# Will this change to a Trainium2 kernel pass its check?

The kernel runs 3 model parts in a row (siglip, confl, internlm) on the 8 cores of one Trainium2 chip. It is written with Tile and Bass and kept as a source tree under src/, which a build step joins into one file. The check builds it, runs it in the instruction-level simulator with the race detector on, and compares the outputs with a reference. The source before the change passes.

## The change

~~~diff
--- a/src/common/attention.py
+++ b/src/common/attention.py
@@ -24,18 +24,18 @@
     v.drain()
     v.tensor_scalar(P, P, sm[:, 2:3], None, ALU.mult).then_inc(s.at_p, 1)
 def turn(nc, a, s, n, i):
-    t, P, ps = nc.tensor, a["P"][:, i % 3, :], a.b16(5 + i % 2, 512)
+    t, P, ps = nc.tensor, a["P"][:, i % 3, :], a.f32(5 + i % 2)
     t.wait_ge(s.at_p, n + i + 1)
     if n + i > 1:
         t.wait_ge(s.at_c, n + i - 1)
     for c in range(4):
-        x = t.transpose(ps[:, c * 128 : c * 128 + 128], P[:, c * 128 : c * 128 + 128], a["ident"][:, :])
+        x = t.matmul(ps[:, c * 128 : c * 128 + 128], P[:, c * 128 : c * 128 + 128], a["ident"][:, :], start=True, stop=True, skip_group_check=True)
     x.then_inc(s.at_t, 1)
 def keep(nc, a, s, n, i):
     nc.scalar.wait_ge(s.at_t, n + i + 1)
     if n + i > 1:
         nc.scalar.wait_ge(s.at_v, n + i - 1)
-    nc.scalar.copy(a["PT"][:, i % 2, :], a.b16(5 + i % 2, 512)).then_inc(s.at_c, 1)
+    nc.scalar.copy(a["PT"][:, i % 2, :], a.f32(5 + i % 2)).then_inc(s.at_c, 1)
 def region(a, i, dh, rows):
     lo = rows * (i % 2)
     return a.bank[PV[i // 4][i % 2]][lo : lo + dh, 0:256]
--- a/src/common/consts.py
+++ b/src/common/consts.py
@@ -7,8 +7,6 @@
     p.memset(ident[:, :], 1.0)
     p.drain()
     p.affine_select(ident[:, :], ident[:, :], [[-1, 128]], ALU.is_equal, 0.0, base=0, channel_multiplier=1).then_inc(s.con_pool, 1)
-    v.memset(a["rowS"][:, :], 0.0).then_inc(s.con_rows, 1)
-    v.memset(a["rowC"][:, :], 0.0).then_inc(s.con_rows, 1)
     for i, value in enumerate((0.0, 1e-06, 0.0, 1e-05)):
         v.memset(a["eps"][:, i : i + 1], value)
     v.memset(sel[:, :, :], 0.0)
--- a/src/common/plan.py
+++ b/src/common/plan.py
@@ -14,7 +14,7 @@
 def tables():
     yield chain(0, 2176, ("ident", [128, 128], BF), ("sel", [128, 2, 32], BF), ("gsum", [128, 128], F), ("selg", [4, 128], BF), ("perm", [128, 128], BF),
                 ("fold", [128, 32], F), ("ident32", [128, 128], F), ("eps", [128, 4], F))
-    yield chain(2176, 11072, ("colS", [128, 48], BF), ("colC", [128, 96], BF), ("rowS", [128, 128], BF), ("rowC", [128, 128], BF), ("vecS", [128, 64], F), ("vecC", [128, 128], F),
+    yield chain(2176, 11072, ("colS", [128, 18], BF), ("vecS", [128, 64], F), ("vecC", [128, 128], F),
                 ("brow", [4, 8, 288], BF), ("gout", [128, 2, 256], F), ("qkvb", [128, 6], F))
     yield chain(11072, 22528, ("xown", [128, 2, 288], F), ("xn0", [128, 288], BF), ("xn1", [128, 288], BF), ("tmp0", [128, 288], F), ("tmp1", [128, 288], F),
                 ("xt0", [128, 288], BF), ("xt1", [128, 288], BF), ("hsend0", [128, 288], BF), ("hsend1", [128, 288], BF), ("st", [128, 2, 6], F),
@@ -39,4 +39,6 @@
                 ("cw_pw1", [128, 2, 8, 128], BF), ("cw_pw2", [128, 1, 1024], BF), ("cw_f2up", [128, 8, 512], BF), ("cw_f2down", [128, 4, 1024], BF))
     yield chain(128480, 144864, ("iw_qkv", [128, 16, 512], BF))
     yield chain(175584, SLAB, ("kTc", [128, 128, 128], BF), ("ics", [128, 2, 64], BF))
+    yield chain(175584, SLAB, ("rowC", [1, 14336], BF))
+    yield chain(144864, 175584, ("rowS", [1, 5632], BF))
 
--- a/src/common/sems.py
+++ b/src/common/sems.py
@@ -1,6 +1,6 @@
 LOCAL = """up_pe up_act dn_pe dn_act dn_dve
 at_s at_m at_e at_p at_t at_c at_v at_x
-con_pool con_dve con_rows fin fin1 fin2 res_in vec_in2 n1_dve n1_pe n1_evd n1_act qk_pe qk_dve qk_act v_pe v_act v_dve res_pe res_act
+con_pool con_dve col_act fin fin1 fin2 res_in vec_in2 n1_dve n1_pe n1_evd n1_act qk_pe qk_dve qk_act v_pe v_act v_dve res_pe res_act
 vec_in cst_dve cst_pool vec_pe vec_dve rot_pe rot_dve rot_act tab_pe tab_dve
 glu_pe glu_act glu_dve cv_pe cv_dve cv_tr cv_act
 sent kt_pe kt_act il_pe il_dve il_act fold_dve il_fold fold_pe fold_w hand_pe y_dve""".split()
--- a/src/common/vectors.py
+++ b/src/common/vectors.py
@@ -3,32 +3,34 @@
 ALU = mybir.AluOpType
 class Vectors:
     def __init__(self):
-        self.width, self.nrows, self.col, self.loads, self.rows = 0, 0, {}, [], {}
-    def columns(self, name, ap, parts=128):
-        k = ap.shape[0] // parts
-        self.col[name] = self.width
-        self.loads.append((False, slice(0, parts), slice(self.width, self.width + k), ap.rearrange("(p k) -> p k", p=parts)))
-        self.width += k
-    def row(self, name, ap):
-        n, w = ap.shape
-        self.rows[name] = self.nrows
-        self.loads.append((True, slice(self.nrows, self.nrows + n), slice(0, w), ap))
-        self.nrows += n
-    def close(self):
-        self.col |= {n: self.width + r for n, r in self.rows.items()}
-def load(eng, vec, cols, rows, sem):
-    for turned, p, f, ap in vec.loads:
-        eng.dma_start(out=(rows if turned else cols)[p, f], in_=ap).then_inc(sem, 16)
-def finish(nc, a, vec, cols, rows, out, bank, loaded, pe, dve, gains=()):
-    v, ps, n, w = nc.vector, a.b16(bank, 128), vec.nrows, vec.width
-    nc.tensor.wait_ge(*loaded)
-    nc.tensor.transpose(ps[:, 0:n], rows[0:n, :], a["ident"][0:n, 0:n]).then_inc(pe[0], 1)
-    v.wait_ge(*loaded)
-    v.tensor_copy(out[:, 0:w], cols[:, 0:w])
-    v.wait_ge(pe[0], pe[1] + 1)
-    x = v.tensor_copy(out[:, w : w + n], ps[:, 0:n])
+        self.n, self.w, self.col, self.loads, self.cuts = 0, 0, {}, [], []
+    def add(self, name, ap, k=1, blocks=1):
+        n = ap.shape[0]
+        self.col[name] = self.w
+        self.loads.append((self.n, n, ap))
+        for b in range(blocks):
+            m = n // blocks
+            for c in range(k):
+                self.cuts.append((self.w, self.n + b * m + c, m // k, k))
+                self.w += 1
+        self.n += n
+def load(eng, vec, row, sem):
+    for lo, n, ap in vec.loads:
+        eng.dma_start(out=row[:, lo : lo + n], in_=ap.rearrange("(r n) -> r n", r=1)).then_inc(sem, 16)
+def columns(nc, a, vec, row, ps, loaded, sem, part=slice(None)):
+    t, one = nc.tensor, a["ident"][0:1, 0:1]
+    if not part.start:
+        t.matmul(ps, a["ident"][:, :], a["sel"][:, 0, 16:17].broadcast_to([128, vec.w]), start=True, stop=True, skip_group_check=True)
+    t.wait_ge(*loaded)
+    for w, lo, n, k in vec.cuts[part]:
+        x = t.matmul(ps[0:n, w : w + 1], row[:, lo : lo + (n - 1) * k + 1 : k], one, start=True, stop=True, skip_group_check=True)
+    x.then_inc(sem, 1)
+def keep(nc, vec, ps, out, ready, sem, gains=()):
+    v = nc.vector
+    v.wait_ge(*ready)
+    x = v.tensor_copy(out[:, 0 : vec.w], ps)
     v.drain()
     for lo, hi in gains:
         x = v.tensor_scalar(out[:, lo:hi], out[:, lo:hi], FACTOR, None, ALU.mult)
-    x.then_inc(dve[0], 1)
+    x.then_inc(sem, 1)
 
--- a/src/confl/plan.py
+++ b/src/confl/plan.py
@@ -4,13 +4,15 @@
 GAINS = ("g_f1", "g_a", "g_c", "g_f2")
 def vectors(vec, ins, pid):
     g = lambda n: ins[f"confl_{n}"]
-    for n in GAINS + ("b_f1", "b_a", "b_c", "b_f2", "b_f1up", "b_f2up"):
-        vec.columns(n, g(n))
+    for n in GAINS + ("b_f1", "b_a", "b_c", "b_f2"):
+        vec.add(n, g(n), 8)
+    for n in ("b_f1up", "b_f2up"):
+        vec.add(n, g(n), 4)
     for n in ("b_q", "b_k", "b_v", "g_dw", "b_dw"):
-        vec.row(n, g(n).rearrange("(h e) -> h e", h=1))
+        vec.add(n, g(n))
     for i, n in enumerate(("b_u", "b_gate")):
-        vec.row(n, g("b_pw1")[bass.ds(pid * 128 + 1024 * i, 128)].rearrange("(h e) -> h e", h=1))
-    vec.row("taps", g("taps"))
+        vec.add(n, g("b_pw1")[bass.ds(pid * 128 + 1024 * i, 128)])
+    vec.add("taps", g("taps").rearrange("j c -> (j c)"), 1, 15)
 def rows(w, k):
     return w.rearrange("(p c) n -> p c n", c=k)
 def load(nc, a, stream, ins, pid):
@@ -23,7 +25,7 @@
         put(WQ + i, a["cw_qkv"][:, i, :, :], rows(g(f"w_{n}"), 8))
     put(WO, a["cw_o"][:, :, :], rows(g("w_o"), 1))
     for i, n in enumerate(("cos", "sin")):
-        put(COS + i, a["cs"][:, i, :, :], g(n).rearrange("(t p) e -> p t e", p=128))
+        put(COS + i, a["cs"][:, i, :, :], g(n).rearrange("(p t) e -> p t e", t=4))
     row("b_f1down")
     row("b_o")
     for i in range(2):
--- a/src/confl/tables.py
+++ b/src/confl/tables.py
@@ -31,8 +31,8 @@
         x = t.matmul(a.f32(4)[:, i * 256 : i * 256 + 256], a["selg"][:, :], a["brow"][:, 6 + i, 0:256], start=True, stop=True, skip_group_check=True)
     x.then_inc(s.tab_pe, 1)
     v.wait_ge(s.tab_pe, 2)
-    v.tensor_copy(a["cosT"][:, :], a.b16(7)[:, 0:512])
-    v.tensor_copy(a["sinT"][:, :], a.b16(7)[:, 512:1024])
+    for i, dst in enumerate((a["cosT"], a["sinT"])):
+        v.tensor_copy(dst[:, :].rearrange("e (p t) -> e t p", t=4), a.b16(7)[:, 512 * i : 512 * i + 512].rearrange("e (t p) -> e t p", t=4))
     v.tensor_scalar(a["gout"][:, 0, :], a.f32(4, 256), FACTOR, None, ALU.mult)
     v.tensor_copy(a["gout"][:, 1, :], a.f32(4)[:, 256:512]).then_inc(s.tab_dve, 1)
 
--- a/src/internlm/keys.py
+++ b/src/internlm/keys.py
@@ -7,9 +7,9 @@
         ps, n = a.b16(banks[i]), 2 * c + i
         if n > 1:
             t.wait_ge(s.kt_act, n - 1)
-        for b in range(GROUP):
-            x = t.transpose(ps[:, b * 128 : b * 128 + 128], a["kTc"][:, GROUP * n + b, :], a["ident"][:, :])
+        for i_s in range(GROUP):
+            x = t.transpose(ps[:, i_s * 128 : i_s * 128 + 128], a["kTc"][:, GROUP * n + i_s, :], a["ident"][:, :])
         x.then_inc(s.kt_pe, 1)
         nc.scalar.wait_ge(s.kt_pe, n + 1)
-        nc.scalar.copy(a["kTc"][:, GROUP * n : GROUP * n + GROUP, :].rearrange("p b s -> p (b s)"), ps).then_inc(s.kt_act, 1)
+        nc.scalar.copy(a["kTc"][:, GROUP * n : GROUP * n + GROUP, :].rearrange("p s b -> p (s b)"), ps).then_inc(s.kt_act, 1)
 
--- a/src/internlm/plan.py
+++ b/src/internlm/plan.py
@@ -1,14 +1,13 @@
 KEYS = 32
-VALS = KEYS + 8
-W = VALS + 2
-VALS2 = W + 6
-WO, ICOS, ISIN = range(VALS2 + 2, VALS2 + 5)
+W = KEYS + 8
+VALS = W + 6
+WO, ICOS, ISIN = range(W + 8, W + 11)
+VALS2 = W + 11
 KB, VB = 16, 32
 def vectors(vec, ins):
-    for i in range(2):
-        vec.columns(f"ilm_g{i}", ins["internlm_g_a"][1024 * i : 1024 * i + 1024])
+    vec.add("ilm_g", ins["internlm_g_a"], 8, 2)
 def keys(nc, a, stream, ins):
-    src = ins["internlm_k_past"].rearrange("b k s e -> s (b k) e")
+    src = ins["internlm_k_past"].rearrange("b k s e -> b (k s) e")
     for c in range(8):
         stream.load(nc.sync, KEYS + c, a["kTc"][:, KB * c : KB * c + KB, :], src[:, KB * c : KB * c + KB, :])
 def values(nc, a, stream, ins, part):
--- a/src/internlm/scores.py
+++ b/src/internlm/scores.py
@@ -9,7 +9,7 @@
     t.wait_ge(s.il_dve, 4)
     t.wait_ge(s.kt_act, 16)
     for b in range(B):
-        x = t.matmul(out[:, b, :], a["kTc"][:, b, :], a["qI"][:, b, :], start=b == 0, stop=b == B - 1, skip_group_check=True)
+        x = t.matmul(out[:, b, :], a["kTc"][:, :, b], a["qI"][:, b, :], start=b == 0, stop=b == B - 1, skip_group_check=True)
     x.then_inc(s.il_pe, 1)
     nc.scalar.wait_ge(s.il_pe, 4)
     nc.scalar.copy(a["sT"][:, :], ps).then_inc(s.il_act, 1)
--- a/src/schedule.py
+++ b/src/schedule.py
@@ -19,55 +19,57 @@
 LATER = "y2 mixI y1_0 hI it1 it2 rot vN snew qb qI sT im isum iP iPb idiag iPT".split()
 def prologue(nc, a, s, stream, ins, vs, vc):
     splan.vectors(vs, ins)
+    vectors.load(nc.gpsimd, vs, a["rowS"], s.vec_in)
     splan.load(nc, a, stream, ins)
-    nc.scalar.wait_ge(s.con_rows, 1)
-    vectors.load(nc.scalar, vs, a["colS"], a["rowS"], s.vec_in)
     consts.make(nc, a, s)
     pid = nc.sync.partition_id()
     entry.residual_load(nc, a, s, ins, pid)
     splan.load_rest(nc, a, stream, ins)
     cplan.vectors(vc, ins, pid)
     iplan.vectors(vc, ins)
-    vc.close()
+    vectors.load(nc.sync, vc, a["rowC"], s.vec_in2)
+    nc.sync.wait_ge(s.vec_dve, 1)
     cplan.load(nc, a, stream, ins, pid)
-    nc.sync.wait_ge(s.con_rows, 2)
-    vectors.load(nc.sync, vc, a["colC"], a["rowC"], s.vec_in2)
+    nc.sync.wait_ge(s.vec_pe, 3)
     iplan.keys(nc, a, stream, ins)
     nc.tensor.wait_ge(s.con_dve, 1)
-    warm(nc, a, 20, 4)
+    ps, pc = a.bank[7][:, 0 : vs.w], a.bank[7][:, 64 : 64 + vc.w]
+    vectors.columns(nc, a, vs, a["rowS"], ps, (s.vec_in, 16 * len(vs.loads)), s.vec_pe, slice(0, 18))
+    nc.scalar.wait_ge(s.vec_pe, 1)
+    nc.scalar.copy(a["colS"][:, :], a.f32(7, 18)).then_inc(s.col_act, 1)
+    nc.tensor.wait_ge(s.col_act, 1)
+    vectors.columns(nc, a, vs, a["rowS"], ps, (s.vec_in, 16 * len(vs.loads)), s.vec_pe, slice(18, None))
+    vectors.columns(nc, a, vc, a["rowC"], pc, (s.vec_in2, 16 * len(vc.loads)), s.vec_pe)
 def later_loads(nc, a, s, stream, ins):
-    nc.sync.wait_ge(s.v_pe, 4)
-    iplan.values(nc, a, stream, ins, 0)
     nc.sync.wait_ge(s.gat[1], 48)
     iplan.weights(nc, a, stream, ins)
+    iplan.values(nc, a, stream, ins, 0)
+    iplan.last(nc, a, stream, ins)
+    nc.sync.wait_ge(s.gat[1], 96)
     iplan.values(nc, a, stream, ins, 1)
-    iplan.last(nc, a, stream, ins)
 def blocks(nc, a, s, stream, vs, vc, full):
     S, C = (lambda n: a["vecS"][:, vs.col[n] :]), (lambda n: a["vecC"][:, vc.col[n] :])
     C1 = lambda n: C(n)[:, 0:1]
-    raw = lambda n: a["colS"][:, vs.col[n] : vs.col[n] + 9]
     key = lambda c: keys.chunk(nc, a, s, stream, c, (4, 7))
     got = lambda h, k, row, factor: chain.collect(nc, a, s, h, k, cplan.ROW[row][1], factor, stream.at(cplan.ROW[row][0]))
     take = lambda h: chain.handover(nc, a, s, h, 1, 288, stream.at(splan.BD))
     go = lambda h, k, n: chain.settle(nc, a, s, h, k, C(f"g_{n}"), C(f"b_{n}"))
-    loaded, g = (s.vec_in, 16 * len(vs.loads)), vs.col["g_m"]
+    g = vs.col["g_m"]
+    gains = [(vc.col[n], vc.col[n] + w) for n, w in (("g_f1", 32), ("ilm_g", 16), ("g_dw", 1))]
     def finish():
-        vectors.finish(nc, a, vs, a["colS"], a["rowS"], a["vecS"], 7, loaded, (s.vec_pe, 0), (s.vec_dve, 0), ((g, g + 9),))
-        nc.scalar.wait_ge(s.vec_dve, 1)
-        nc.vector.wait_ge(s.vec_dve, 1)
-        nc.tensor.wait_ge(s.vec_dve, 1)
-    siglip.start(nc, a, s, stream, loaded, raw("b_a"), raw("g_a"), S("b_q"), finish)
+        vectors.keep(nc, vs, a.bank[7][:, 0 : vs.w], a["vecS"], (s.vec_pe, 2), s.vec_dve, ((g, g + 9),))
+        vectors.keep(nc, vc, a.bank[7][:, 64 : 64 + vc.w], a["vecC"], (s.vec_pe, 3), s.vec_dve, gains)
+        nc.scalar.wait_ge(s.vec_dve, 2)
+        nc.tensor.wait_ge(s.vec_dve, 2)
+    siglip.start(nc, a, s, stream, S("b_q"), finish)
     siglip.mixes(nc, a, s, stream, S("g_m"), S("b_m"))
     nc.tensor.wait_ge(s.at_x, 4)
     key(0)
     up_bias = a["vecS"][:, vs.col["b_up"] : vs.col["b_up"] + 4], S("b_up_t")
     siglip.up(nc, a, s, stream, 0, up_bias)
-    gains = [(vc.col[n], vc.col[n] + 8) for n in cplan.GAINS + ("ilm_g0", "ilm_g1")] + [(vc.col["g_dw"], vc.col["g_dw"] + 1)]
     nc.tensor.wait_ge(s.kt_act, 2)
-    vectors.finish(nc, a, vc, a["colC"], a["rowC"], a["vecC"], 4, (s.vec_in2, 16 * len(vc.loads)), (s.vec_pe, 1), (s.vec_dve, 1), gains)
     tables.expand(nc, a, s, stream, C("taps"))
     siglip.down(nc, a, s, stream, 0)
-    nc.tensor.wait_ge(s.vec_dve, 2)
     tables.turn(nc, a, s, stream)
     siglip.up(nc, a, s, stream, 1, up_bias)
     take(0)
@@ -100,9 +102,9 @@
     for h in range(2):
         conv.glu(nc, a, s, stream, h, 4, C1)
     nc.tensor.wait_ge(s.kt_act, 6)
-    iqkv.fold(nc, a, s, stream, C("ilm_g0"), 0)
+    iqkv.fold(nc, a, s, stream, C("ilm_g"), 0)
     conv.taps(nc, a, s)
-    iqkv.fold(nc, a, s, stream, C("ilm_g1"), 1)
+    iqkv.fold(nc, a, s, stream, C("ilm_g")[:, 8:], 1)
     warm(nc, a, 20, 2)
     conv.norm(nc, a, s, C1)
     for h in range(2):
--- a/src/siglip/layer.py
+++ b/src/siglip/layer.py
@@ -3,17 +3,15 @@
 from src.siglip import entry, plan, qkv
 from src.siglip.config import D, DH, FF, K, W
 ACT = mybir.ActivationFunctionType
-def start(nc, a, s, stream, loaded, bias, gain, rows, finish):
-    nc.tensor.wait_ge(*loaded)
-    qkv.fold(nc, a, s, stream, bias)
+def start(nc, a, s, stream, rows, finish):
+    qkv.fold(nc, a, s, stream)
     entry.residual(nc, a, s)
     for pair in range(2):
         for j in range(2):
             entry.statistics(nc, a, 2 * pair + j, stream.at(plan.X0 + 2 * pair + j))
         entry.normalize(nc, a, s, pair)
         if pair == 0:
-            nc.vector.wait_ge(*loaded)
-            qkv.scale(nc, a, s, gain)
+            qkv.scale(nc, a, s)
         for j in range(2):
             entry.turn(nc, a, s, 2 * pair + j)
             entry.keep(nc, a, s, 2 * pair + j)
--- a/src/siglip/plan.py
+++ b/src/siglip/plan.py
@@ -1,14 +1,13 @@
-from src.siglip.config import DH, QKV
+from src.siglip.config import DH
 X0, X1, X2, X3, WQ, WK, WV, WO, UP, DOWN, DOWN_T, BO, BD = range(13)
 def vectors(vec, ins):
     g = lambda n: ins[f"siglip_{n}"]
-    for n in ("g_a", "b_a", "g_m", "b_m"):
-        vec.columns(n, g(n))
-    vec.columns("b_up", g("b_up")[0:512])
+    for n in ("b_a", "g_a", "g_m", "b_m"):
+        vec.add(n, g(n), 9)
     for n in ("b_q", "b_k", "b_v"):
-        vec.row(n, g(n).rearrange("(h e) -> h e", e=DH))
-    vec.row("b_up_t", g("b_up")[512:538].rearrange("(h e) -> h e", h=1))
-    vec.close()
+        vec.add(n, g(n), 1, 2)
+    vec.add("b_up", g("b_up")[0:512], 4)
+    vec.add("b_up_t", g("b_up")[512:538])
 def rows(w, k):
     return w.rearrange("(p c) n -> p c n", c=k)
 def load(nc, a, stream, ins):
@@ -16,8 +15,8 @@
     x = g("x").rearrange("(t p) n -> p t n", p=128)
     for t, eng in enumerate((nc.sync, nc.scalar, nc.sync, nc.scalar)):
         stream.load(eng, X0 + t, a["xnat"][:, t, :], x[:, t, :])
-    for i, n in enumerate(("w_q", "w_k", "w_v")):
-        stream.load(nc.sync, WQ + i, a["sw_qkv"][:, i, :, :], rows(g(n), 9))
+    for i, (n, eng) in enumerate((("w_q", nc.sync), ("w_k", nc.scalar), ("w_v", nc.sync))):
+        stream.load(eng, WQ + i, a["sw_qkv"][:, i, :, :], rows(g(n), 9))
 def load_rest(nc, a, stream, ins):
     g = lambda n: ins[f"siglip_{n}"]
     put = lambda i, out, in_: stream.load(nc.sync, i, out, in_)
--- a/src/siglip/qkv.py
+++ b/src/siglip/qkv.py
@@ -4,8 +4,9 @@
 ALU = mybir.AluOpType
 ACT = mybir.ActivationFunctionType
 BANKS = (4, 7, 5, 6)
-def fold(nc, a, s, stream, bias):
-    t, w, ps = nc.tensor, a["sw_qkv"], a.f32(4, 6)
+def fold(nc, a, s, stream):
+    t, w, ps, bias = nc.tensor, a["sw_qkv"], a.f32(4, 6), a["colS"][:, 0:9]
+    t.wait_ge(s.col_act, 1)
     for i in range(3):
         t.wait_ge(*stream.at(plan.WQ + i))
         for hd in range(HEADS):
@@ -13,8 +14,9 @@
             for c in range(K):
                 x = t.matmul(out, w[:, i, c, hd * DH : hd * DH + DH], bias[:, c : c + 1], start=c == 0, stop=c == K - 1, skip_group_check=True)
         x.then_inc(s.fold_pe, 1)
-def scale(nc, a, s, gain):
-    w = a["sw_qkv"]
+def scale(nc, a, s):
+    w, gain = a["sw_qkv"], a["colS"][:, 9:18]
+    nc.vector.wait_ge(s.col_act, 1)
     for i in range(3):
         nc.vector.wait_ge(s.fold_pe, i + 1)
         nc.vector.tensor_tensor(w[:, i, :, :], w[:, i, :, :], gain.unsqueeze(2).broadcast_to([128, K, QKV]), ALU.mult).then_inc(s.fold_w, 1)
~~~

## Review

The diff rewrites the prologue of src/schedule.py, where vector rows now load into rowS and rowC and the tensor engine fills bank 7 before the first fold. This look asks what the prologue and blocks contain around those hunks, and in which order the engines meet the loads, the waits and bank 7.

~~~text
$ cat -n src/schedule.py | sed -n '1,80p'
1	from concourse import mybir
2	from src.common import consts, outputs, plan, vectors
3	from src.common.arena import Arena
4	from src.common.sems import Sems
5	from src.common.stream import Stream
6	from src.common.warm import warm
7	from src.confl import attn, chain, conv, ff, tables
8	from src.confl import plan as cplan
9	from src.confl import qkv as cqkv
10	from src.internlm import keys, mix, scores, spread
11	from src.internlm import plan as iplan
12	from src.internlm import qkv as iqkv
13	from src.siglip import entry
14	from src.siglip import layer as siglip
15	from src.siglip import plan as splan
16	BF = mybir.dt.bfloat16
17	TAIL = "hI it1 it2 rot vN snew qb qI sT im isum iP iPb idiag iPT hall1 ident ident32 ics iw_qkv kTc xown recv0 sel selg brow st mv tot nw gout gsum eps y1_0 y1_1"
18	LAST = "vN idiag iPT vC0 vC1 mixI iw_o part0 recv0 perm y1_1 sel y2"
19	LATER = "y2 mixI y1_0 hI it1 it2 rot vN snew qb qI sT im isum iP iPb idiag iPT".split()
20	def prologue(nc, a, s, stream, ins, vs, vc):
21	    splan.vectors(vs, ins)
22	    splan.load(nc, a, stream, ins)
23	    nc.scalar.wait_ge(s.con_rows, 1)
24	    vectors.load(nc.scalar, vs, a["colS"], a["rowS"], s.vec_in)
25	    consts.make(nc, a, s)
26	    pid = nc.sync.partition_id()
27	    entry.residual_load(nc, a, s, ins, pid)
28	    splan.load_rest(nc, a, stream, ins)
29	    cplan.vectors(vc, ins, pid)
30	    iplan.vectors(vc, ins)
31	    vc.close()
32	    cplan.load(nc, a, stream, ins, pid)
33	    nc.sync.wait_ge(s.con_rows, 2)
34	    vectors.load(nc.sync, vc, a["colC"], a["rowC"], s.vec_in2)
35	    iplan.keys(nc, a, stream, ins)
36	    nc.tensor.wait_ge(s.con_dve, 1)
37	    warm(nc, a, 20, 4)
38	def later_loads(nc, a, s, stream, ins):
39	    nc.sync.wait_ge(s.v_pe, 4)
40	    iplan.values(nc, a, stream, ins, 0)
41	    nc.sync.wait_ge(s.gat[1], 48)
42	    iplan.weights(nc, a, stream, ins)
43	    iplan.values(nc, a, stream, ins, 1)
44	    iplan.last(nc, a, stream, ins)
45	def blocks(nc, a, s, stream, vs, vc, full):
46	    S, C = (lambda n: a["vecS"][:, vs.col[n] :]), (lambda n: a["vecC"][:, vc.col[n] :])
47	    C1 = lambda n: C(n)[:, 0:1]
48	    raw = lambda n: a["colS"][:, vs.col[n] : vs.col[n] + 9]
49	    key = lambda c: keys.chunk(nc, a, s, stream, c, (4, 7))
50	    got = lambda h, k, row, factor: chain.collect(nc, a, s, h, k, cplan.ROW[row][1], factor, stream.at(cplan.ROW[row][0]))
51	    take = lambda h: chain.handover(nc, a, s, h, 1, 288, stream.at(splan.BD))
52	    go = lambda h, k, n: chain.settle(nc, a, s, h, k, C(f"g_{n}"), C(f"b_{n}"))
53	    loaded, g = (s.vec_in, 16 * len(vs.loads)), vs.col["g_m"]
54	    def finish():
55	        vectors.finish(nc, a, vs, a["colS"], a["rowS"], a["vecS"], 7, loaded, (s.vec_pe, 0), (s.vec_dve, 0), ((g, g + 9),))
56	        nc.scalar.wait_ge(s.vec_dve, 1)
57	        nc.vector.wait_ge(s.vec_dve, 1)
58	        nc.tensor.wait_ge(s.vec_dve, 1)
59	    siglip.start(nc, a, s, stream, loaded, raw("b_a"), raw("g_a"), S("b_q"), finish)
60	    siglip.mixes(nc, a, s, stream, S("g_m"), S("b_m"))
61	    nc.tensor.wait_ge(s.at_x, 4)
62	    key(0)
63	    up_bias = a["vecS"][:, vs.col["b_up"] : vs.col["b_up"] + 4], S("b_up_t")
64	    siglip.up(nc, a, s, stream, 0, up_bias)
65	    gains = [(vc.col[n], vc.col[n] + 8) for n in cplan.GAINS + ("ilm_g0", "ilm_g1")] + [(vc.col["g_dw"], vc.col["g_dw"] + 1)]
66	    nc.tensor.wait_ge(s.kt_act, 2)
67	    vectors.finish(nc, a, vc, a["colC"], a["rowC"], a["vecC"], 4, (s.vec_in2, 16 * len(vc.loads)), (s.vec_pe, 1), (s.vec_dve, 1), gains)
68	    tables.expand(nc, a, s, stream, C("taps"))
69	    siglip.down(nc, a, s, stream, 0)
70	    nc.tensor.wait_ge(s.vec_dve, 2)
71	    tables.turn(nc, a, s, stream)
72	    siglip.up(nc, a, s, stream, 1, up_bias)
73	    take(0)
74	    siglip.down(nc, a, s, stream, 1, (lambda: go(0, 1, "f1"),))
75	    up1 = lambda h: ff.up(nc, a, s, stream, h, "f1", 10 + 4 * h, 2, C("b_f1up"), cplan.F1UP)
76	    down1 = lambda h, *hooks: ff.down(nc, a, s, stream, h, "f1", 10 + 4 * h, (24 + 4 * h, 18 + 4 * h, 6), cplan.F1DOWN, hooks)
77	    up1(0)
78	    take(1)
79	    down1(0, lambda: go(1, 1, "f1"))
80	    ff.send(nc, a, s, 0)
~~~

Those lines show the old order: tensor waits con_dve, warms, then siglip.start runs with finish on bank 7. In the changed prologue the column matmuls fill bank 7 before siglip.start, and DVE empties it in finish. Following entry.residual_load, named at line 27: which banks and waits do the functions of src/siglip/entry.py use?

~~~text
$ cat -n src/siglip/entry.py | sed -n '1,60p'
1	from concourse import bass, mybir
2	from src.common.rsqrt import FACTOR, rsqrt
3	from src.siglip import plan
4	from src.siglip.config import EPS, K, W
5	ALU = mybir.AluOpType
6	CUT = 5
7	def statistics(nc, a, t, loaded):
8	    v, x, st = nc.vector, a["xnat"][:, t, :], a["st1"][:, t, :, :]
9	    v.wait_ge(*loaded)
10	    for i in range(3):
11	        v.bn_stats(st[:, i, :], x[:, i * 384 : i * 384 + 384])
12	    v.drain()
13	    v.bn_aggr(a["mv1"][:, t, :], st)
14	def normalize(nc, a, s, pair):
15	    v, mv, nx = nc.vector, a["mv1"], a["nx1"][:, pair, :]
16	    v.drain()
17	    v.tensor_scalar(nx, mv[:, 2 * pair : 2 * pair + 2, 1], -1.0, -EPS, ALU.mult, ALU.add)
18	    r = rsqrt(v, nx, a["nw1"][:, pair, :, :])
19	    v.drain()
20	    v.tensor_scalar(r, r, FACTOR, None, ALU.mult)
21	    v.drain()
22	    for j in range(2):
23	        t = 2 * pair + j
24	        if pair:
25	            v.wait_ge(s.n1_pe, 2 * j + 2)
26	        v.tensor_scalar(a[f"xn1_{j}"][:, :], a["xnat"][:, t, :], mv[:, t, 0:1], r[:, j : j + 1], ALU.subtract, ALU.mult).then_inc(s.n1_dve, 1)
27	def turn(nc, a, s, t):
28	    p, xn = nc.tensor, a[f"xn1_{t % 2}"][:, :].rearrange("r (p c) -> r c p", c=K)
29	    p.wait_ge(s.n1_dve, t + 1)
30	    for first, last, b, sem in ((0, CUT, 0, s.n1_act), (CUT, K, 2, s.n1_evd)):
31	        if t > 1:
32	            p.wait_ge(sem, t - 1)
33	        for c in range(first, last):
34	            o = (c - first) * 128
35	            i = p.transpose(a.b16(b + t % 2)[:, o : o + 128], xn[:, c, :], a["ident"][:, :])
36	        i.then_inc(s.n1_pe, 1)
37	def keep(nc, a, s, t):
38	    out = a["h1"][:, :, t * 128 : t * 128 + 128]
39	    view = lambda b, n: a.b16(b + t % 2)[:, 0 : n * 128].rearrange("p (c t) -> p c t", c=n)
40	    nc.scalar.wait_ge(s.n1_pe, 2 * t + 1)
41	    nc.scalar.copy(out[:, 0:CUT, :], view(0, CUT)).then_inc(s.n1_act, 1)
42	    nc.vector.wait_ge(s.n1_pe, 2 * t + 2)
43	    nc.vector.tensor_copy(out[:, CUT:K, :], view(2, K - CUT)).then_inc(s.n1_evd, 1)
44	def residual_load(nc, a, s, ins, pid):
45	    for t in range(4):
46	        nc.sync.dma_start(out=a["x64"][16 * t : 16 * t + 16, :], in_=ins["siglip_x"][bass.ds(pid * 16 + 128 * t, 16), :]).then_inc(s.res_in, 16)
47	def residual(nc, a, s):
48	    nc.tensor.wait_ge(s.res_in, 64)
49	    for h in range(2):
50	        ps, r = a.f32(5 + h, W), slice(32 * h, 32 * h + 32)
51	        for g in range(4):
52	            i = nc.tensor.matmul(ps[32 * g : 32 * g + 32, :], a["ident"][r, r], a["x64"][r, W * g : W * g + W], start=True, stop=True, skip_group_check=True)
53	        i.then_inc(s.res_pe, 1)
54	        nc.scalar.wait_ge(s.res_pe, h + 1)
55	        nc.scalar.copy(a["xown"][:, h, 0:W], ps).then_inc(s.res_act, 1)
~~~

The lines of src/schedule.py show finish being handed to siglip.start at line 59, and the diff shows the start of that function without the place where finish is called. Following siglip.start: what does src/siglip/layer.py put on the tensor and vector engines before finish runs?

~~~text
$ cat -n src/siglip/layer.py | sed -n '1,60p'
1	from concourse import mybir
2	from src.common import attention, exchange, mlp, own
3	from src.siglip import entry, plan, qkv
4	from src.siglip.config import D, DH, FF, K, W
5	ACT = mybir.ActivationFunctionType
6	def start(nc, a, s, stream, loaded, bias, gain, rows, finish):
7	    nc.tensor.wait_ge(*loaded)
8	    qkv.fold(nc, a, s, stream, bias)
9	    entry.residual(nc, a, s)
10	    for pair in range(2):
11	        for j in range(2):
12	            entry.statistics(nc, a, 2 * pair + j, stream.at(plan.X0 + 2 * pair + j))
13	        entry.normalize(nc, a, s, pair)
14	        if pair == 0:
15	            nc.vector.wait_ge(*loaded)
16	            qkv.scale(nc, a, s, gain)
17	        for j in range(2):
18	            entry.turn(nc, a, s, 2 * pair + j)
19	            entry.keep(nc, a, s, 2 * pair + j)
20	        if pair == 0:
21	            finish()
22	            qkv.biases(nc, a, s, rows)
23	        qkv.keys(nc, a, s, pair)
24	    qkv.keep(nc, a, s)
25	    qkv.values(nc, a, s)
26	def mixes(nc, a, s, stream, gain, bias_m):
27	    q = lambda hd, t: a["qT"][0:DH, hd, t * 128 : t * 128 + 128]
28	    k = lambda hd: a["kT"][0:DH, hd, :]
29	    v = lambda c, hd: a["V"][:, c, hd * DH : hd * DH + DH]
30	    mix = lambda hd, h: a["mixT"][0:DH, hd, h * 256 : h * 256 + 256]
31	    bias = lambda hd: a["qkvb"][0:DH, 4 + hd : 5 + hd]
32	    nc.tensor.wait_ge(s.qk_dve, 2)
33	    nc.tensor.wait_ge(s.qk_act, 2)
34	    nc.tensor.wait_ge(s.v_act, 2)
35	    nc.tensor.wait_ge(s.v_dve, 2)
36	    nc.gpsimd.wait_ge(s.v_pe, 4)
37	    exchange.credit(nc, s, s.free, *(a[n][:] for n in ("recv0", "recv1", "hall0", "hall1")))
38	    nc.gpsimd.wait_ge(s.free, exchange.ARRIVE)
39	    hooks = {5: lambda: project(nc, a, s, stream, 0), 8: lambda: collect(nc, a, s, stream, 0)}
40	    nc.vector.wait_ge(s.res_act, 2)
41	    attention.run(nc, a, s, 0, q, k, v, mix, bias, DH, 0, hooks)
42	    project(nc, a, s, stream, 1, lambda: spread(nc, a, s, 0, gain, bias_m))
43	    collect(nc, a, s, stream, 1)
44	    spread(nc, a, s, 1, gain, bias_m)
45	def project(nc, a, s, stream, h, *hooks):
46	    lhs = lambda m, u: a["mixT"][0:DH, m, h * 256 + u * 128 : h * 256 + u * 128 + 128]
47	    ready = [(s.at_x, 2 * h + 1), (s.at_x, 2 * h + 2)]
48	    mlp.down(nc, a, s, h, (6 * h, 3 * h, 3 * h), D, lhs, [DH, DH], a["sw_o"], ready, stream.at(plan.WO), True, hooks)
49	    exchange.scatter(nc, s, a[f"recv{h}"][:, :, :], a[f"part{h}"][:, :, :], s.sct[h])
50	def spread(nc, a, s, h, gain, bias):
51	    own.average(nc, a, s, h, 0, a["eps"][:, 0:2])
52	    own.normalize(nc, a, s, h, 0, W, gain, bias)
53	    nc.gpsimd.wait_ge(s.own_dve[h], 2)
54	    exchange.gather(nc, s, a[f"hall{h}"][:, :, 0:W], a[f"hsend{h}"][:, 0:W], s.gat[h])
55	def up(nc, a, s, stream, h, bias):
56	    cols = a["sw_up"][:, :, 0:512].rearrange("p c (q m) -> p c m q", m=4)
57	    w = lambda c, m: cols[:, c, m, :] if m < 4 else a["sw_up"][:, c, 512:538]
58	    mlp.up(nc, a, s, h, 5 * h, K, w, FF, ACT.Gelu_apprx_tanh, lambda m: bias[0][:, m : m + 1] if m < 4 else bias[1][:, 0:1], 1, stream.at(plan.UP))
59	def down(nc, a, s, stream, h, hooks=()):
60	    lhs = lambda m, u: a[f"hid{h}"][0 : FF[m], m, u * 128 : u * 128 + 128]
~~~

Entry.turn uses PSUM banks 0 to 3 through b + t % 2, residual uses banks 5 and 6, and finish follows the first pair. Those lines therefore leave bank 7 alone before finish, and the diff shows fold in bank 4. Following the plan hunk: which tiles share the bytes of rowS at 144864 and rowC at 175584?

~~~text
$ cat -n src/common/plan.py | sed -n '1,50p'
1	from concourse import mybir
2	BF, F = mybir.dt.bfloat16, mybir.dt.float32
3	SLAB = 208896
4	def chain(o, end, *items):
5	    out = {}
6	    for name, shape, dtype in items:
7	        n = 4 if dtype == F else 2
8	        for s in shape[1:]:
9	            n *= s
10	        out[name] = (o, shape, dtype)
11	        o += -(-n // 32) * 32
12	    assert o <= end, (items[0][0], o, end)
13	    return out
14	def tables():
15	    yield chain(0, 2176, ("ident", [128, 128], BF), ("sel", [128, 2, 32], BF), ("gsum", [128, 128], F), ("selg", [4, 128], BF), ("perm", [128, 128], BF),
16	                ("fold", [128, 32], F), ("ident32", [128, 128], F), ("eps", [128, 4], F))
17	    yield chain(2176, 11072, ("colS", [128, 48], BF), ("colC", [128, 96], BF), ("rowS", [128, 128], BF), ("rowC", [128, 128], BF), ("vecS", [128, 64], F), ("vecC", [128, 128], F),
18	                ("brow", [4, 8, 288], BF), ("gout", [128, 2, 256], F), ("qkvb", [128, 6], F))
19	    yield chain(11072, 22528, ("xown", [128, 2, 288], F), ("xn0", [128, 288], BF), ("xn1", [128, 288], BF), ("tmp0", [128, 288], F), ("tmp1", [128, 288], F),
20	                ("xt0", [128, 288], BF), ("xt1", [128, 288], BF), ("hsend0", [128, 288], BF), ("hsend1", [128, 288], BF), ("st", [128, 2, 6], F),
21	                ("mv", [128, 2, 2], F), ("tot", [128, 2, 4], F), ("nw", [128, 2, 2, 4], F), ("y0_0", [128, 288], BF), ("y0_1", [128, 288], BF), ("y1_0", [128, 256], BF), ("y1_1", [128, 256], BF), ("y2", [128, 256], BF))
22	    yield chain(22528, 55296, ("hall0", [128, 8, 288], BF), ("hall1", [128, 8, 288], BF), ("part0", [128, 2, 1152], BF), ("part1", [128, 2, 1152], BF),
23	                ("recv0", [128, 2, 1152], BF), ("recv1", [128, 2, 1152], BF), ("hid0", [128, 5, 256], BF), ("hid1", [128, 5, 256], BF))
24	    yield chain(22528, 50176, ("h1", [128, 9, 512], BF), ("xnat", [128, 4, 1152], BF), ("xn1_0", [128, 1152], BF), ("xn1_1", [128, 1152], BF),
25	                ("st1", [128, 4, 3, 6], F), ("mv1", [128, 4, 2], F), ("nx1", [128, 2, 2], F), ("nw1", [128, 2, 2, 2], F), ("x64", [64, 1152], BF))
26	    yield chain(55296, 67776, ("qT", [128, 2, 512], BF), ("kT", [128, 2, 512], BF), ("V", [128, 4, 144], BF), ("P", [128, 3, 512], BF),
27	                ("PT", [128, 2, 512], BF), ("mixT", [128, 2, 512], BF), ("sm", [128, 4, 4], F))
28	    yield chain(67776, 86272, ("cs", [128, 2, 4, 32], BF), ("cexp", [128, 8, 128], BF), ("cosT", [128, 512], BF), ("sinT", [128, 512], BF), ("swap", [128, 128], BF),
29	                ("diag", [128, 15, 128], BF), ("uT", [128, 526], BF), ("qraw", [128, 512], BF), ("kraw", [128, 512], BF), ("vraw", [128, 2, 256], BF), ("rt", [128, 2, 256], F),
30	                ("sig", [128, 2, 256], F), ("cst", [128, 4, 6], F), ("cmv", [128, 4, 2], F), ("csq", [128, 2, 4], F), ("ctot", [128, 2, 4], F), ("cstall", [128, 8, 8], F), ("cn", [128, 4, 128], BF))
31	    yield chain(67776, 86272, ("hI", [128, 8, 128], BF), ("it1", [128, 384], F), ("it2", [128, 384], F), ("rot", [128, 384], F), ("vN", [128, 128], BF),
32	                ("snew", [128, 2], F), ("qb", [128, 256], BF), ("qI", [128, 128, 2], BF), ("sT", [128, 256], F), ("im", [128, 4], F), ("isum", [128, 8], F),
33	                ("iP", [128, 2, 128], F), ("iPb", [128, 2, 128], BF), ("idiag", [128, 2, 128], BF), ("iPT", [128, 128, 2], BF), ("mixI", [128, 256], BF))
34	    yield chain(94880, 128480, ("sw_qkv", [128, 3, 9, 144], BF), ("sw_o", [72, 2, 1152], BF), ("sw_up", [128, 9, 538], BF), ("sw_down", [128, 5, 1152], BF))
35	    yield chain(86272, 102656, ("vC0", [128, 64, 128], BF))
36	    yield chain(102656, 110848, ("iw_o", [128, 2, 2048], BF))
37	    yield chain(112096, 128480, ("vC1", [128, 64, 128], BF))
38	    yield chain(128480, 175584, ("cw_f1up", [128, 8, 512], BF), ("cw_f1down", [128, 4, 1024], BF), ("cw_qkv", [128, 3, 8, 128], BF), ("cw_o", [128, 1, 1024], BF),
39	                ("cw_pw1", [128, 2, 8, 128], BF), ("cw_pw2", [128, 1, 1024], BF), ("cw_f2up", [128, 8, 512], BF), ("cw_f2down", [128, 4, 1024], BF))
40	    yield chain(128480, 144864, ("iw_qkv", [128, 16, 512], BF))
41	    yield chain(175584, SLAB, ("kTc", [128, 128, 128], BF), ("ics", [128, 2, 64], BF))
~~~

The lines of src/siglip/layer.py show finish at line 21, followed by biases and keys. The diff moves the w_k load to nc.scalar through stream.load and renumbers the entries of src/internlm/plan.py. Following stream.load and stream.at: how does src/common/stream.py choose the semaphore and count for each entry, and does queue or issue order matter?

~~~text
$ cat -n src/common/stream.py | sed -n '1,50p'
1	RING = 16
2	class Stream:
3	    def __init__(self, tc):
4	        self.ring = [tc.alloc_semaphore(f"load{i}") for i in range(RING)]
5	    def at(self, i):
6	        return self.ring[i % RING], 16 * (i // RING + 1)
7	    def load(self, eng, i, out, in_):
8	        if i >= RING:
9	            eng.wait_ge(self.ring[i % RING], 16 * (i // RING))
10	        eng.dma_start(out=out, in_=in_).then_inc(self.ring[i % RING], 16)
~~~

The lines of src/siglip/layer.py show scale running after the first normalize and biases after finish. The diff changes fold and scale in src/siglip/qkv.py and drops the waits on loaded. Which banks, waits and tiles do fold, scale, biases and keys use on the tensor, scalar and vector engines around the use of bank 7?

~~~text
$ cat -n src/siglip/qkv.py | sed -n '1,70p'
1	from concourse import mybir
2	from src.siglip import plan
3	from src.siglip.config import DH, HEADS, K, QKV, SCALE
4	ALU = mybir.AluOpType
5	ACT = mybir.ActivationFunctionType
6	BANKS = (4, 7, 5, 6)
7	def fold(nc, a, s, stream, bias):
8	    t, w, ps = nc.tensor, a["sw_qkv"], a.f32(4, 6)
9	    for i in range(3):
10	        t.wait_ge(*stream.at(plan.WQ + i))
11	        for hd in range(HEADS):
12	            out = ps[0:DH, 2 * i + hd : 2 * i + hd + 1]
13	            for c in range(K):
14	                x = t.matmul(out, w[:, i, c, hd * DH : hd * DH + DH], bias[:, c : c + 1], start=c == 0, stop=c == K - 1, skip_group_check=True)
15	        x.then_inc(s.fold_pe, 1)
16	def scale(nc, a, s, gain):
17	    w = a["sw_qkv"]
18	    for i in range(3):
19	        nc.vector.wait_ge(s.fold_pe, i + 1)
20	        nc.vector.tensor_tensor(w[:, i, :, :], w[:, i, :, :], gain.unsqueeze(2).broadcast_to([128, K, QKV]), ALU.mult).then_inc(s.fold_w, 1)
21	def biases(nc, a, s, rows):
22	    nc.vector.wait_ge(s.fold_pe, 3)
23	    nc.vector.tensor_tensor(a["qkvb"][0:DH, :], a.f32(4, 6)[0:DH, :], rows[0:DH, 0:6], ALU.add).then_inc(s.fold_dve, 1)
24	def keys(nc, a, s, h):
25	    t, h1, w = nc.tensor, a["h1"], a["sw_qkv"]
26	    t.wait_ge(s.n1_act, 2 * h + 2)
27	    t.wait_ge(s.n1_evd, 2 * h + 2)
28	    if not h:
29	        t.wait_ge(s.fold_dve, 1)
30	        t.wait_ge(s.res_act, 2)
31	    for g in range(4):
32	        i, hd = g // 2, g % 2
33	        t.wait_ge(s.fold_w, i + 1)
34	        ps = a.f32(BANKS[g])[0:DH, h * 256 : h * 256 + 256]
35	        for c in range(K):
36	            x = t.matmul(ps, w[:, i, c, hd * DH : hd * DH + DH], h1[:, c, h * 256 : h * 256 + 256], start=c == 0, stop=c == K - 1, skip_group_check=True)
37	        x.then_inc(s.qk_pe, 1)
38	def keep(nc, a, s):
39	    for g in range(4):
40	        i, hd = g // 2, g % 2
41	        ps, b = a.f32(BANKS[g])[0:DH, :], a["qkvb"][0:DH, g : g + 1]
42	        if i:
43	            nc.scalar.wait_ge(s.qk_pe, 5 + g)
44	            nc.scalar.activation(a["kT"][0:DH, hd, :], ps, ACT.Identity, bias=b).then_inc(s.qk_act, 1)
45	        else:
46	            nc.vector.wait_ge(s.qk_pe, 5 + g)
47	            nc.vector.tensor_scalar(a["qT"][0:DH, hd, :], ps, b, SCALE, ALU.add, ALU.mult).then_inc(s.qk_dve, 1)
48	def values(nc, a, s):
49	    t, h1, w = nc.tensor, a["h1"], a["sw_qkv"]
50	    t.wait_ge(s.fold_w, 3)
51	    for u in range(4):
52	        ps = a.f32(u, QKV)
53	        for c in range(K):
54	            x = t.matmul(ps, h1[:, c, u * 128 : u * 128 + 128], w[:, 2, c, :], start=c == 0, stop=c == K - 1)
55	        x.then_inc(s.v_pe, 1)
56	        eng, sem = ((nc.scalar, s.v_act), (nc.vector, s.v_dve))[u % 2]
57	        eng.wait_ge(s.v_pe, u + 1)
58	        (eng.tensor_copy if u % 2 else eng.copy)(a["V"][:, u, 0:QKV], ps).then_inc(sem, 1)
~~~

Those lines show keys using bank 7 only behind fold_dve, which DVE raises after finish, and the tile table with the diff puts rowS over cw_qkv, cw_o and cw_pw1, and rowC over kTc. The ring waits for entry i-16. Following gat[1], kTc and the removed names in the diff: who increments, waits, reads and writes them across src?

~~~text
$ grep -rnE 'gat\[|gat\b|def gather|kTc|con_rows|colC|row[SC]"|QKV|VALS|PV\b|LATER|LAST\b|TAIL' src
src/schedule.py:17:TAIL = "hI it1 it2 rot vN snew qb qI sT im isum iP iPb idiag iPT hall1 ident ident32 ics iw_qkv kTc xown recv0 sel selg brow st mv tot nw gout gsum eps y1_0 y1_1"
src/schedule.py:18:LAST = "vN idiag iPT vC0 vC1 mixI iw_o part0 recv0 perm y1_1 sel y2"
src/schedule.py:19:LATER = "y2 mixI y1_0 hI it1 it2 rot vN snew qb qI sT im isum iP iPb idiag iPT".split()
src/schedule.py:23:    nc.scalar.wait_ge(s.con_rows, 1)
src/schedule.py:24:    vectors.load(nc.scalar, vs, a["colS"], a["rowS"], s.vec_in)
src/schedule.py:33:    nc.sync.wait_ge(s.con_rows, 2)
src/schedule.py:34:    vectors.load(nc.sync, vc, a["colC"], a["rowC"], s.vec_in2)
src/schedule.py:41:    nc.sync.wait_ge(s.gat[1], 48)
src/schedule.py:55:        vectors.finish(nc, a, vs, a["colS"], a["rowS"], a["vecS"], 7, loaded, (s.vec_pe, 0), (s.vec_dve, 0), ((g, g + 9),))
src/schedule.py:67:    vectors.finish(nc, a, vc, a["colC"], a["rowC"], a["vecC"], 4, (s.vec_in2, 16 * len(vc.loads)), (s.vec_pe, 1), (s.vec_dve, 1), gains)
src/schedule.py:92:    nc.gpsimd.wait_ge(s.gat[1], 48)
src/schedule.py:130:    nc.gpsimd.wait_ge(s.gat[1], 96)
src/schedule.py:151:    with tc.tile_critical(name="blocks", done={(s.fin, 1): a.listed(None, range(8), LATER) + [full[0][:, :]]}):
src/schedule.py:155:        for sem, n in ((s.gat[1], 96), (s.y_dve, 3), (s.yout0, 16 * 8), (s.il_dve, 1), (s.dn_act, 42), (s.dn_dve, 14), (s.up_act, 26), stream.at(iplan.ISIN)):
src/schedule.py:159:    with tc.tile_critical(name="tail", done={(s.fin1, 1): a.listed(TAIL, (0, 1, 2, 3, 4, 5)) + [full[1][:, :]]}):
src/schedule.py:165:    with tc.tile_critical(name="last", done={(s.fin2, 1): a.listed(LAST, (0, 1, 2, 3, 5, 6)) + [full[2][:, :]]}):
src/internlm/mix.py:13:            t.wait_ge(*stream.at((plan.VALS2 if part else plan.VALS) + c // plan.VB))
src/internlm/spread.py:24:    exchange.gather(nc, s, a["hall1"][:, :, 0:256], hs, s.gat[1])
src/internlm/plan.py:2:VALS = KEYS + 8
src/internlm/plan.py:3:W = VALS + 2
src/internlm/plan.py:4:VALS2 = W + 6
src/internlm/plan.py:5:WO, ICOS, ISIN = range(VALS2 + 2, VALS2 + 5)
src/internlm/plan.py:13:        stream.load(nc.sync, KEYS + c, a["kTc"][:, KB * c : KB * c + KB, :], src[:, KB * c : KB * c + KB, :])
src/internlm/plan.py:18:        stream.load(nc.sync, (VALS2 if part else VALS) + c, a[f"vC{part}"][:, VB * c : VB * c + VB, :], src[:, lo : lo + VB, :])
src/internlm/scores.py:12:        x = t.matmul(out[:, b, :], a["kTc"][:, b, :], a["qI"][:, b, :], start=b == 0, stop=b == B - 1, skip_group_check=True)
src/internlm/qkv.py:18:    v.wait_ge(s.gat[1], ARRIVE * arrived)
src/internlm/qkv.py:19:    nc.scalar.wait_ge(s.gat[1], ARRIVE * arrived)
src/internlm/keys.py:11:            x = t.transpose(ps[:, b * 128 : b * 128 + 128], a["kTc"][:, GROUP * n + b, :], a["ident"][:, :])
src/internlm/keys.py:14:        nc.scalar.copy(a["kTc"][:, GROUP * n : GROUP * n + GROUP, :].rearrange("p b s -> p (b s)"), ps).then_inc(s.kt_act, 1)
src/common/mlp.py:7:    t.wait_ge(s.gat[h], ARRIVE * arrived)
src/common/consts.py:10:    v.memset(a["rowS"][:, :], 0.0).then_inc(s.con_rows, 1)
src/common/consts.py:11:    v.memset(a["rowC"][:, :], 0.0).then_inc(s.con_rows, 1)
src/common/plan.py:17:    yield chain(2176, 11072, ("colS", [128, 48], BF), ("colC", [128, 96], BF), ("rowS", [128, 128], BF), ("rowC", [128, 128], BF), ("vecS", [128, 64], F), ("vecC", [128, 128], F),
src/common/plan.py:41:    yield chain(175584, SLAB, ("kTc", [128, 128, 128], BF), ("ics", [128, 2, 64], BF))
src/common/attention.py:6:PV = ((2, 3), (4, 7))
src/common/attention.py:41:    return a.bank[PV[i // 4][i % 2]][lo : lo + dh, 0:256]
src/common/exchange.py:2:def gather(nc, s, out, src, sem):
src/common/sems.py:3:con_pool con_dve con_rows fin fin1 fin2 res_in vec_in2 n1_dve n1_pe n1_evd n1_act qk_pe qk_dve qk_act v_pe v_act v_dve res_pe res_act
src/common/sems.py:17:        self.gat, self.sct = (self.gat0, self.gat1), (self.sct0, self.sct1)
src/confl/chain.py:24:    exchange.gather(nc, s, a[f"hall{h}"][:, :, 0:W], a[f"hsend{h}"][:, 0:W], s.gat[h])
(49 lines in all)
~~~

The tile table shows sw_qkv under vC0, sw_up and sw_down under vC1, and cw_f1up and cw_f1down under iw_qkv. Those lines do not show what the attention hunk meets. Following turn and keep in the diff: which banks does src/common/attention.py give scores, transposes and PV, and which halves are live together?

~~~text
$ cat -n src/common/attention.py | sed -n '1,80p'
1	from concourse import mybir
2	ALU = mybir.AluOpType
3	ACT = mybir.ActivationFunctionType
4	AX = mybir.AxisListType
5	COMBOS = 8
6	PV = ((2, 3), (4, 7))
7	def score(nc, a, s, n, i, q, k):
8	    if n + i > 1:
9	        nc.tensor.wait_ge(s.at_e, n + i - 1)
10	    nc.tensor.matmul(a.f32(i % 2), q(i % 2, i // 2), k(i % 2), start=True, stop=True).then_inc(s.at_s, 1)
11	def peak(nc, a, s, n, i):
12	    nc.vector.wait_ge(s.at_s, n + i + 1)
13	    nc.vector.tensor_reduce(a["sm"][:, i % 4, 0:1], a.f32(i % 2), AX.X, ALU.max, negate=True).then_inc(s.at_m, 1)
14	def power(nc, a, s, n, i):
15	    sm = a["sm"][:, i % 4, :]
16	    nc.scalar.wait_ge(s.at_m, n + i + 1)
17	    if n + i > 2:
18	        nc.scalar.wait_ge(s.at_t, n + i - 2)
19	    nc.scalar.activation(a["P"][:, i % 3, :], a.f32(i % 2), ACT.Exp, bias=sm[:, 0:1], accum_out=sm[:, 1:2]).then_inc(s.at_e, 1)
20	def scale(nc, a, s, n, i):
21	    v, sm, P = nc.vector, a["sm"][:, i % 4, :], a["P"][:, i % 3, :]
22	    v.wait_ge(s.at_e, n + i + 1)
23	    v.reciprocal(sm[:, 2:3], sm[:, 1:2])
24	    v.drain()
25	    v.tensor_scalar(P, P, sm[:, 2:3], None, ALU.mult).then_inc(s.at_p, 1)
26	def turn(nc, a, s, n, i):
27	    t, P, ps = nc.tensor, a["P"][:, i % 3, :], a.b16(5 + i % 2, 512)
28	    t.wait_ge(s.at_p, n + i + 1)
29	    if n + i > 1:
30	        t.wait_ge(s.at_c, n + i - 1)
31	    for c in range(4):
32	        x = t.transpose(ps[:, c * 128 : c * 128 + 128], P[:, c * 128 : c * 128 + 128], a["ident"][:, :])
33	    x.then_inc(s.at_t, 1)
34	def keep(nc, a, s, n, i):
35	    nc.scalar.wait_ge(s.at_t, n + i + 1)
36	    if n + i > 1:
37	        nc.scalar.wait_ge(s.at_v, n + i - 1)
38	    nc.scalar.copy(a["PT"][:, i % 2, :], a.b16(5 + i % 2, 512)).then_inc(s.at_c, 1)
39	def region(a, i, dh, rows):
40	    lo = rows * (i % 2)
41	    return a.bank[PV[i // 4][i % 2]][lo : lo + dh, 0:256]
42	def weigh(nc, a, s, n, i, v, dh, rows):
43	    nc.tensor.wait_ge(s.at_c, n + i + 1)
44	    c0 = (i // 2 % 2) * 128
45	    po = region(a, i, dh, rows)[:, c0 : c0 + 128]
46	    for c in range(4):
47	        x = nc.tensor.matmul(po, v(c, i % 2), a["PT"][:, i % 2, c * 128 : c * 128 + 128], start=c == 0, stop=c == 3, skip_group_check=True)
48	    x.then_inc(s.at_v, 1)
49	def out(nc, a, s, n, i, mix, bias, dh, rows):
50	    nc.vector.wait_ge(s.at_v, n + i + 1)
51	    nc.vector.tensor_scalar(mix(i % 2, i // 4), region(a, i, dh, rows), bias(i % 2), None, ALU.add).then_inc(s.at_x, 1)
52	def run(nc, a, s, n, q, k, v, mix, bias, dh, rows, hooks):
53	    score(nc, a, s, n, 0, q, k)
54	    peak(nc, a, s, n, 0)
55	    power(nc, a, s, n, 0)
56	    score(nc, a, s, n, 1, q, k)
57	    peak(nc, a, s, n, 1)
58	    for i in range(COMBOS + 1):
59	        if i < COMBOS:
60	            if i + 1 < COMBOS:
61	                power(nc, a, s, n, i + 1)
62	            scale(nc, a, s, n, i)
63	            if i + 2 < COMBOS:
64	                score(nc, a, s, n, i + 2, q, k)
65	                peak(nc, a, s, n, i + 2)
66	            turn(nc, a, s, n, i)
67	            keep(nc, a, s, n, i)
68	        if i:
69	            weigh(nc, a, s, n, i - 1, v, dh, rows)
70	            if (i - 1) % 4 > 1:
71	                out(nc, a, s, n, i - 1, mix, bias, dh, rows)
72	        hooks.get(i, lambda: None)()
~~~

Those lines put attention's transposes in banks 5 and 6, PV in banks 2, 3, 4 and 7. The search shows gat[1] waits of 48 and 96 in src/schedule.py, and mix.py line 13 waiting for VALS and VALS2. Following the new wait of 96 in later_loads: where does that count arrive, and which reads of vC0 and vC1 stand before it?

~~~text
$ cat -n src/schedule.py | sed -n '90,168p'
90	    warm(nc, a, 10, 4)
91	    cqkv.rotate(nc, a, s, 1)
92	    nc.gpsimd.wait_ge(s.gat[1], 48)
93	    for h in range(2):
94	        outputs.send(nc, s, full[0], a[f"y0_{h}"][:, :], h, s.yout0)
95	    attn.run(nc, a, s, stream, 8, 4, (32, 26, 6), lambda h: got(h, 3, "b_o", 1.0), lambda h: go(h, 3, "c"))
96	    key(1)
97	    key(2)
98	    nc.tensor.wait_ge(s.dn_act, 30)
99	    nc.tensor.wait_ge(s.dn_dve, 10)
100	    for h in range(2):
101	        conv.glu(nc, a, s, stream, h, 4, C1)
102	    nc.tensor.wait_ge(s.kt_act, 6)
103	    iqkv.fold(nc, a, s, stream, C("ilm_g0"), 0)
104	    conv.taps(nc, a, s)
105	    iqkv.fold(nc, a, s, stream, C("ilm_g1"), 1)
106	    warm(nc, a, 20, 2)
107	    conv.norm(nc, a, s, C1)
108	    for h in range(2):
109	        conv.project(nc, a, s, stream, h, (40 + 4 * h, 30 + 2 * h, 10 + 2 * h))
110	    nc.tensor.wait_ge(s.cv_dve, 4)
111	    for j, h in enumerate((1, 0)):
112	        key(3 + 2 * j)
113	        got(h, 4, "b_pw2", 1.0)
114	        go(h, 4, "f2")
115	        key(4 + 2 * j)
116	    key(7)
117	    up2 = lambda j, h: ff.up(nc, a, s, stream, h, "f2", 18 + 4 * j, 5, C("b_f2up"), cplan.F2UP)
118	    down2 = lambda j, h, *hooks: ff.down(nc, a, s, stream, h, "f2", 18 + 4 * j, (48 + 4 * j, 34 + 4 * j, 14), cplan.F2DOWN, hooks)
119	    up2(0, 1)
120	    down2(0, 1)
121	    ff.send(nc, a, s, 1)
122	    up2(1, 0)
123	    got(1, 5, "b_f2down", 0.5)
124	    def last_norm():
125	        chain.mean(nc, a, s, 1, 5)
126	        chain.final(nc, a, s, 1, 5)
127	    down2(1, 0, last_norm)
128	    spread.run(nc, a, s, 3, 11)
129	    ff.send(nc, a, s, 0)
130	    nc.gpsimd.wait_ge(s.gat[1], 96)
131	def tail(nc, a, s, stream, full):
132	    got = lambda: chain.collect(nc, a, s, 0, 5, cplan.ROW["b_f2down"][1], 0.5, stream.at(cplan.B_F2))
133	    outputs.send(nc, s, full[1], a["y1_1"][:, :], 1, s.yout1)
134	    iqkv.project(nc, a, s, 6, got)
135	    chain.mean(nc, a, s, 0, 5)
136	    iqkv.rotate(nc, a, s, stream)
137	    chain.final(nc, a, s, 0, 5)
138	    nc.gpsimd.wait_ge(s.y_dve, 4)
139	    outputs.send(nc, s, full[1], a["y1_0"][:, :], 0, s.yout1)
140	    scores.cached(nc, a, s)
141	    scores.softmax(nc, a, s)
142	def run(tc, ins, outs):
143	    nc = tc.nc
144	    ins = {n: t[(slice(None),) * len(t.shape)] for n, t in ins.items()}
145	    a = Arena(nc, plan.SLAB)
146	    for table in plan.tables():
147	        a.place(table)
148	    s, stream = Sems(tc), Stream(tc)
149	    vs, vc = vectors.Vectors(), vectors.Vectors()
150	    full = [nc.dram_tensor(f"full{i}", list(o.shape), BF) for i, o in enumerate(outs)]
151	    with tc.tile_critical(name="blocks", done={(s.fin, 1): a.listed(None, range(8), LATER) + [full[0][:, :]]}):
152	        prologue(nc, a, s, stream, ins, vs, vc)
153	        later_loads(nc, a, s, stream, ins)
154	        blocks(nc, a, s, stream, vs, vc, full)
155	        for sem, n in ((s.gat[1], 96), (s.y_dve, 3), (s.yout0, 16 * 8), (s.il_dve, 1), (s.dn_act, 42), (s.dn_dve, 14), (s.up_act, 26), stream.at(iplan.ISIN)):
156	            nc.sync.wait_ge(sem, n)
157	        nc.sync.nop().then_inc(s.fin, 1)
158	    outputs.store(nc.sync, outs[0], full[0])
159	    with tc.tile_critical(name="tail", done={(s.fin1, 1): a.listed(TAIL, (0, 1, 2, 3, 4, 5)) + [full[1][:, :]]}):
160	        tail(nc, a, s, stream, full)
161	        for sem, n in ((s.il_dve, 7), (s.yout1, 16 * 8)):
162	            nc.sync.wait_ge(sem, n)
163	        nc.sync.nop().then_inc(s.fin1, 1)
164	    outputs.store(nc.sync, outs[1], full[1])
165	    with tc.tile_critical(name="last", done={(s.fin2, 1): a.listed(LAST, (0, 1, 2, 3, 5, 6)) + [full[2][:, :]]}):
166	        mix.values(nc, a, s, stream)
167	        mix.project(nc, a, s, stream)
168	        mix.collect(nc, a, s, 7)
~~~

Those lines show gat[1] already waited at 96 on gpsimd and sync at the end of blocks, and mix running in the last section, so vC1 is read after that wait; the rest of src/internlm/plan.py remains unread. Following attention's widened f32(5 + i % 2): which other lines use PSUM banks?

~~~text
$ grep -rnE '(f32|bank|b16)[(\[][^47]|sync\.dma|nc\.sync, s|= nc\.sync|"cs"\]|cexp' src
src/schedule.py:26:    pid = nc.sync.partition_id()
src/internlm/mix.py:6:    t, ps = nc.tensor, a.f32(5, 256)
src/internlm/mix.py:24:            x = t.matmul(a.f32(bank), a["mixI"][:, g * 128 : g * 128 + 128], a["iw_o"][:, g, n * 512 : n * 512 + 512], start=g == 0, stop=g == 1)
src/internlm/mix.py:28:        (eng.tensor_copy if n % 2 else eng.copy)(part[:, n * 512 : n * 512 + 512], a.f32(bank)).then_inc(sem, 1)
src/internlm/mix.py:35:    t, ps, recv = nc.tensor, a.f32(6, 256), flat(a["recv0"])
src/internlm/spread.py:14:    t.matmul(a.f32(BANK, 1), a["gsum"][:, :], st[:, 0:1], start=True, stop=True).then_inc(s.il_pe, 1)
src/internlm/spread.py:16:    v.tensor_scalar(tot[:, 1:2], a.f32(BANK, 1), -1.0 / 256, -EPS, ALU.mult, ALU.add)
src/internlm/scores.py:7:    t, ps = nc.tensor, a.f32(2, 256)
src/internlm/scores.py:18:        x = t.transpose(a.f32(3, 256)[:, g * 128 : g * 128 + 128], a["sT"][:, g * 128 : g * 128 + 128], a["ident32"][:, :])
src/internlm/scores.py:21:    v, sc = a.f32(3, 256).rearrange("p (g s) -> p g s", g=2), nc.scalar
src/internlm/qkv.py:29:        x = t.matmul(a.f32(0), hI[:, c % 8, :], a["iw_qkv"][:, c, :], start=c == 0, stop=c == K - 1)
src/internlm/qkv.py:33:    t, v, ps = nc.tensor, nc.vector, a.f32(0)
src/internlm/qkv.py:50:    pt = a.b16(1, 256)
src/internlm/keys.py:7:        ps, n = a.b16(banks[i]), 2 * c + i
src/common/warm.py:4:        nc.tensor.matmul(a.f32(bank), a["ident"][:, :], zeros, start=True, stop=True, skip_group_check=True)
src/common/arena.py:21:        return [self.t[n][(slice(None),) * len(self.t[n].shape)] for n in names] + [self.bank[b][:, :] for b in banks]
src/common/arena.py:24:    def f32(self, i, n=512):
src/common/arena.py:25:        return self.bank[i][:, 0:n]
src/common/arena.py:26:    def b16(self, i, n=1024):
src/common/arena.py:27:        return self.bank[i][:, :].bitcast(BF16)[:, 0:n]
src/common/mlp.py:10:        ps = a.f32((n + m) % 2, 256)
src/common/mlp.py:26:        ps, dve = a.f32(2 + q % 2, cols), both and q % 2
src/common/plan.py:28:    yield chain(67776, 86272, ("cs", [128, 2, 4, 32], BF), ("cexp", [128, 8, 128], BF), ("cosT", [128, 512], BF), ("sinT", [128, 512], BF), ("swap", [128, 128], BF),
src/common/vectors.py:23:    v, ps, n, w = nc.vector, a.b16(bank, 128), vec.nrows, vec.width
src/common/own.py:7:    t, ps, recv, sel = nc.tensor, a.f32(BANK + h, W), a[f"recv{h}"], a["sel"]
src/common/own.py:20:    v.scalar_tensor_tensor(x, a.f32(BANK + h, W), factor, x, ALU.mult, ALU.add)
src/common/own.py:31:    t, ps = nc.tensor, a.f32(BANK + h, 2)
src/common/own.py:36:    v, ps, tot = nc.vector, a.f32(BANK + h, 2), a["tot"][:, h, :]
src/common/attention.py:10:    nc.tensor.matmul(a.f32(i % 2), q(i % 2, i // 2), k(i % 2), start=True, stop=True).then_inc(s.at_s, 1)
src/common/attention.py:13:    nc.vector.tensor_reduce(a["sm"][:, i % 4, 0:1], a.f32(i % 2), AX.X, ALU.max, negate=True).then_inc(s.at_m, 1)
src/common/attention.py:19:    nc.scalar.activation(a["P"][:, i % 3, :], a.f32(i % 2), ACT.Exp, bias=sm[:, 0:1], accum_out=sm[:, 1:2]).then_inc(s.at_e, 1)
src/common/attention.py:27:    t, P, ps = nc.tensor, a["P"][:, i % 3, :], a.b16(5 + i % 2, 512)
src/common/attention.py:38:    nc.scalar.copy(a["PT"][:, i % 2, :], a.b16(5 + i % 2, 512)).then_inc(s.at_c, 1)
src/common/attention.py:41:    return a.bank[PV[i // 4][i % 2]][lo : lo + dh, 0:256]
src/confl/chain.py:8:    v, t, x, y, ps = nc.vector, nc.tensor, a["xown"][:, h, :], a[f"y0_{h}"], a.f32(own.BANK + h, Ws)
src/confl/tables.py:7:    v, cs, ident = nc.vector, a["cs"], a["ident"]
src/confl/tables.py:11:            e = a["cexp"][:, 4 * i + t, :].rearrange("p (h z e) -> p h z e", h=2, z=2)
src/confl/tables.py:27:        x = t.transpose(a.b16(7)[:, n * 128 : n * 128 + 128], a["cexp"][:, n, :], a["ident"][:, :])
src/confl/plan.py:26:        put(COS + i, a["cs"][:, i, :, :], g(n).rearrange("(t p) e -> p t e", p=128))
src/confl/conv.py:18:            x = t.matmul(a.f32(GLU[h][i], 256), w[:, i, c, :], tokens.half(hall, c), start=c == 0, stop=c == K - 1)
(61 lines in all)
~~~

Those printed lines show own and chain using banks BANK + h; the list stopped before the rest of src/confl. Following cplan.load, which must not overwrite rowS over cw_qkv, cw_o and cw_pw1: which queue carries each load in src/confl/plan.py, and which indices do they fill?

~~~text
$ cat -n src/confl/plan.py | sed -n '1,50p'
1	from concourse import bass
2	(F1UP, F1DOWN, WQ, WK, WV, WO, COS, SIN, B_F1, B_O, PW1U, PW1G, PW2, B_PW2, F2UP, F2DOWN, B_F2, G_OUT, B_OUT) = range(13, 32)
3	ROW = {"b_f1down": (B_F1, 2), "b_o": (B_O, 3), "b_pw2": (B_PW2, 4), "b_f2down": (B_F2, 5), "g_out": (G_OUT, 6), "b_out": (B_OUT, 7)}
4	GAINS = ("g_f1", "g_a", "g_c", "g_f2")
5	def vectors(vec, ins, pid):
6	    g = lambda n: ins[f"confl_{n}"]
7	    for n in GAINS + ("b_f1", "b_a", "b_c", "b_f2", "b_f1up", "b_f2up"):
8	        vec.columns(n, g(n))
9	    for n in ("b_q", "b_k", "b_v", "g_dw", "b_dw"):
10	        vec.row(n, g(n).rearrange("(h e) -> h e", h=1))
11	    for i, n in enumerate(("b_u", "b_gate")):
12	        vec.row(n, g("b_pw1")[bass.ds(pid * 128 + 1024 * i, 128)].rearrange("(h e) -> h e", h=1))
13	    vec.row("taps", g("taps"))
14	def rows(w, k):
15	    return w.rearrange("(p c) n -> p c n", c=k)
16	def load(nc, a, stream, ins, pid):
17	    g = lambda n: ins[f"confl_{n}"]
18	    put = lambda i, out, in_: stream.load(nc.sync, i, out, in_)
19	    row = lambda n: put(ROW[n][0], a["brow"][:, ROW[n][1], 0:256], g(n).rearrange("(g w) -> g w", g=4))
20	    put(F1UP, a["cw_f1up"][:, :, :], rows(g("w_f1up"), 8))
21	    put(F1DOWN, a["cw_f1down"][:, :, :], rows(g("w_f1down"), 4))
22	    for i, n in enumerate("qkv"):
23	        put(WQ + i, a["cw_qkv"][:, i, :, :], rows(g(f"w_{n}"), 8))
24	    put(WO, a["cw_o"][:, :, :], rows(g("w_o"), 1))
25	    for i, n in enumerate(("cos", "sin")):
26	        put(COS + i, a["cs"][:, i, :, :], g(n).rearrange("(t p) e -> p t e", p=128))
27	    row("b_f1down")
28	    row("b_o")
29	    for i in range(2):
30	        put(PW1U + i, a["cw_pw1"][:, i, :, :], rows(g("w_pw1"), 8)[:, :, bass.ds(pid * 128 + 1024 * i, 128)])
31	    put(PW2, a["cw_pw2"][:, :, :], rows(g("w_pw2"), 1))
32	    row("b_pw2")
33	    put(F2UP, a["cw_f2up"][:, :, :], rows(g("w_f2up"), 8))
34	    put(F2DOWN, a["cw_f2down"][:, :, :], rows(g("w_f2down"), 4))
35	    for n in ("b_f2down", "g_out", "b_out"):
36	        row(n)
~~~

The bank list stopped at src/confl/conv.py line 18, so the other users of banks 5 and 6 in src/confl did not show. The change widens attention's writes to whole banks 5 and 6. Following that: which confl lines use PSUM tiles, nc.sync, or the waits around the second attention run?

~~~text
$ grep -rnE '(f32|b16|bank)[(\[]|BANK|GLU =|nc\.sync|attention\.run|tensor\.wait_ge|t\.wait_ge' src/confl
src/confl/chain.py:8:    v, t, x, y, ps = nc.vector, nc.tensor, a["xown"][:, h, :], a[f"y0_{h}"], a.f32(own.BANK + h, Ws)
src/confl/chain.py:12:    t.wait_ge(s.y_dve, h + 1)
src/confl/tables.py:25:    t.wait_ge(s.tab_dve, 1)
src/confl/tables.py:27:        x = t.transpose(a.b16(7)[:, n * 128 : n * 128 + 128], a["cexp"][:, n, :], a["ident"][:, :])
src/confl/tables.py:30:        t.wait_ge(*stream.at(plan.G_OUT + i))
src/confl/tables.py:31:        x = t.matmul(a.f32(4)[:, i * 256 : i * 256 + 256], a["selg"][:, :], a["brow"][:, 6 + i, 0:256], start=True, stop=True, skip_group_check=True)
src/confl/tables.py:34:    v.tensor_copy(a["cosT"][:, :], a.b16(7)[:, 0:512])
src/confl/tables.py:35:    v.tensor_copy(a["sinT"][:, :], a.b16(7)[:, 512:1024])
src/confl/tables.py:36:    v.tensor_scalar(a["gout"][:, 0, :], a.f32(4, 256), FACTOR, None, ALU.mult)
src/confl/tables.py:37:    v.tensor_copy(a["gout"][:, 1, :], a.f32(4)[:, 256:512]).then_inc(s.tab_dve, 1)
src/confl/attn.py:5:    nc.tensor.wait_ge(s.rot_dve, 8)
src/confl/attn.py:6:    nc.tensor.wait_ge(s.rot_act, 4)
src/confl/attn.py:13:    attention.run(nc, a, s, n, q, k, v, mix, lambda hd: 0.0, DH, 64, hooks)
src/confl/plan.py:18:    put = lambda i, out, in_: stream.load(nc.sync, i, out, in_)
src/confl/conv.py:10:GLU = ((0, 1), (2, 3))
src/confl/conv.py:14:    t.wait_ge(s.gat[h], ARRIVE * arrived)
src/confl/conv.py:16:        t.wait_ge(*stream.at(plan.PW1U + i))
src/confl/conv.py:18:            x = t.matmul(a.f32(GLU[h][i], 256), w[:, i, c, :], tokens.half(hall, c), start=c == 0, stop=c == K - 1)
src/confl/conv.py:21:    nc.scalar.activation(a["sig"][:, h, :], a.f32(GLU[h][1], 256), ACT.Sigmoid, bias=vec("b_gate")).then_inc(s.glu_act, 1)
src/confl/conv.py:24:    nc.vector.scalar_tensor_tensor(a["uT"][:, 7 + 256 * h : 263 + 256 * h], a.f32(GLU[h][0], 256), vec("b_u"), a["sig"][:, h, :], ALU.add, ALU.mult).then_inc(s.glu_dve, 1)
src/confl/conv.py:30:            x = p.matmul(a.f32(CV[t], 128), a["uT"][:, t * 128 + j : t * 128 + j + 128], a["diag"][:, j, :], start=j == 0, stop=j == TAPS - 1)
src/confl/conv.py:33:        v.bn_stats(a["cst"][:, t, :], a.f32(CV[t], 128))
src/confl/conv.py:57:        v.tensor_scalar(a["cn"][:, t, :], a.f32(CV[t], 128), tot[:, 0, t : t + 1], rs[:, t : t + 1], ALU.subtract, ALU.mult).then_inc(s.cv_dve, 1)
src/confl/conv.py:58:        nc.tensor.wait_ge(s.cv_dve, t + 1)
src/confl/conv.py:59:        nc.tensor.transpose(a.b16(5 + h, 256)[:, (t % 2) * 128 : (t % 2) * 128 + 128], a["cn"][:, t, :], a["ident"][:, :]).then_inc(s.cv_tr, 1)
src/confl/conv.py:62:            nc.scalar.activation(a["mixT"][:, 0, h * 256 : h * 256 + 256], a.b16(5 + h, 256), ACT.Silu, bias=vec("b_dw"), scale=vec("g_dw")).then_inc(s.cv_act, 1)
src/confl/qkv.py:12:    t.wait_ge(s.gat[h], ARRIVE * arrived)
src/confl/qkv.py:14:        t.wait_ge(*stream.at(plan.WQ + i))
src/confl/qkv.py:16:            t.wait_ge(*((s.rot_dve, 1), (s.rot_dve, 2), (s.rot_act, 1))[i])
src/confl/qkv.py:18:            x = t.matmul(a.f32(ACC[i], 256), w[:, i, c, :], tokens.half(hall, c), start=c == 0, stop=c == K - 1)
src/confl/qkv.py:25:            v.tensor_scalar(raw[:, cols], a.f32(ACC[i], 256), vec("b_k" if i else "b_q"), 1.0 if i else SCALE, ALU.add, ALU.mult).then_inc(s.rot_dve, 1)
src/confl/qkv.py:28:            nc.scalar.activation(a["vraw"][:, h, :], a.f32(ACC[2], 256), ACT.Identity, bias=vec("b_v")).then_inc(s.rot_act, 1)
src/confl/qkv.py:29:    t.wait_ge(s.dn_act, copies[0])
src/confl/qkv.py:30:    t.wait_ge(s.dn_dve, copies[1])
src/confl/qkv.py:32:        t.wait_ge(s.rot_dve, 4 * h + i + 1)
src/confl/qkv.py:33:        t.matmul(a.f32(SWAP[i], 256), a["swap"][:, :], raw[:, cols], start=True, stop=True).then_inc(s.rot_pe, 1)
src/confl/qkv.py:34:    t.wait_ge(s.rot_act, 2 * h + 1)
src/confl/qkv.py:36:        x = t.transpose(a.b16(VT, 256)[:, u * 128 : u * 128 + 128], a["vraw"][:, h, u * 128 : u * 128 + 128], a["ident"][:, :])
src/confl/qkv.py:43:        v.tensor_tensor(t1, a.f32(SWAP[i], 256), a["sinT"][:, cols], ALU.mult)
src/confl/qkv.py:48:    nc.scalar.copy(a["V"][:, 2 * h : 2 * h + 2, 0:128], a.b16(VT, 256).rearrange("p (u e) -> p u e", u=2)).then_inc(s.rot_act, 1)
~~~

The last two listings show every cplan load going through nc.sync in index order 13 to 31, so all stand behind the vec_dve wait, and confl attention starting after rot_dve 8 and rot_act 4. The code of consts.make, the k_past shape and the weights function stayed unread.

## Verdict

1. The change gathers vector rows in rowS and rowC, turns them into columns in bank 7, widens attention's transposes to f32, and reorders keys, cos/sin and late loads.
2. rowS ends at 144864+11264=156128, over cw_qkv, cw_o and cw_pw1. confl/plan.py:18 puts those loads on sync, behind vec_dve 1, which follows vec_pe 2. rowC lies over kTc, whose loads wait for vec_pe 3. Closed.
3. Bank 7: fold uses 4, residual 5 and 6, turn 0 to 3 (entry.py:30-35). qkv.keys follows finish (layer.py:20-23), whose tensor wait is vec_dve 2. Closed.
4. Dropped DVE self-wait: the second keep drains vecS before biases; the drains at entry.py:12 and 16 in the next pair follow the vecC gains. Closed.
5. Cycle: sync's vec_dve 1 needs the first pair and vec_in2, issued earlier on sync. gat[1] 96 is already awaited at schedule.py:155, and vC1 is read in the last section, behind mix.py:13's stream wait. No cycle seen.
6. Ring: 40-52 follow sync order; each load waits for i-16 (stream.py:8-9). w_k is entry 5, its slot's first user. Closed.
7. Attention: f32 stays within banks 5 and 6. The cos/sin order is undone in tables.turn. Closed.
8. Weighs most: the key layout, [e, s, b] read as kTc[:, :, b]. It is likely right; the k_past shape, consts.make and the weights function stayed unread, so these remain open, judged low.

Forecast: passes.

## The check

~~~text
tile_stack_siglip_confl_internlm.py: 37 modules, 1307 lines
Relative error of output 0 in the simulator: 3.739e-03
Relative error of output 1 in the simulator: 5.089e-03
Relative error of output 2 in the simulator: 6.544e-03
1 passed
~~~

## What the pass rests on

The check passed with errors of 3.739e-03, 5.089e-03 and 6.544e-03 on the three outputs. The trace rests on the two sync waits that keep the weight and key loads off rowS and rowC. Following the prologue in the changed source: how do these waits stand in the file, and what precedes each on sync?

~~~text
$ cat -n src/schedule.py | sed -n '20,75p'
20	def prologue(nc, a, s, stream, ins, vs, vc):
21	    splan.vectors(vs, ins)
22	    vectors.load(nc.gpsimd, vs, a["rowS"], s.vec_in)
23	    splan.load(nc, a, stream, ins)
24	    consts.make(nc, a, s)
25	    pid = nc.sync.partition_id()
26	    entry.residual_load(nc, a, s, ins, pid)
27	    splan.load_rest(nc, a, stream, ins)
28	    cplan.vectors(vc, ins, pid)
29	    iplan.vectors(vc, ins)
30	    vectors.load(nc.sync, vc, a["rowC"], s.vec_in2)
31	    nc.sync.wait_ge(s.vec_dve, 1)
32	    cplan.load(nc, a, stream, ins, pid)
33	    nc.sync.wait_ge(s.vec_pe, 3)
34	    iplan.keys(nc, a, stream, ins)
35	    nc.tensor.wait_ge(s.con_dve, 1)
36	    ps, pc = a.bank[7][:, 0 : vs.w], a.bank[7][:, 64 : 64 + vc.w]
37	    vectors.columns(nc, a, vs, a["rowS"], ps, (s.vec_in, 16 * len(vs.loads)), s.vec_pe, slice(0, 18))
38	    nc.scalar.wait_ge(s.vec_pe, 1)
39	    nc.scalar.copy(a["colS"][:, :], a.f32(7, 18)).then_inc(s.col_act, 1)
40	    nc.tensor.wait_ge(s.col_act, 1)
41	    vectors.columns(nc, a, vs, a["rowS"], ps, (s.vec_in, 16 * len(vs.loads)), s.vec_pe, slice(18, None))
42	    vectors.columns(nc, a, vc, a["rowC"], pc, (s.vec_in2, 16 * len(vc.loads)), s.vec_pe)
43	def later_loads(nc, a, s, stream, ins):
44	    nc.sync.wait_ge(s.gat[1], 48)
45	    iplan.weights(nc, a, stream, ins)
46	    iplan.values(nc, a, stream, ins, 0)
47	    iplan.last(nc, a, stream, ins)
48	    nc.sync.wait_ge(s.gat[1], 96)
49	    iplan.values(nc, a, stream, ins, 1)
50	def blocks(nc, a, s, stream, vs, vc, full):
51	    S, C = (lambda n: a["vecS"][:, vs.col[n] :]), (lambda n: a["vecC"][:, vc.col[n] :])
52	    C1 = lambda n: C(n)[:, 0:1]
53	    key = lambda c: keys.chunk(nc, a, s, stream, c, (4, 7))
54	    got = lambda h, k, row, factor: chain.collect(nc, a, s, h, k, cplan.ROW[row][1], factor, stream.at(cplan.ROW[row][0]))
55	    take = lambda h: chain.handover(nc, a, s, h, 1, 288, stream.at(splan.BD))
56	    go = lambda h, k, n: chain.settle(nc, a, s, h, k, C(f"g_{n}"), C(f"b_{n}"))
57	    g = vs.col["g_m"]
58	    gains = [(vc.col[n], vc.col[n] + w) for n, w in (("g_f1", 32), ("ilm_g", 16), ("g_dw", 1))]
59	    def finish():
60	        vectors.keep(nc, vs, a.bank[7][:, 0 : vs.w], a["vecS"], (s.vec_pe, 2), s.vec_dve, ((g, g + 9),))
61	        vectors.keep(nc, vc, a.bank[7][:, 64 : 64 + vc.w], a["vecC"], (s.vec_pe, 3), s.vec_dve, gains)
62	        nc.scalar.wait_ge(s.vec_dve, 2)
63	        nc.tensor.wait_ge(s.vec_dve, 2)
64	    siglip.start(nc, a, s, stream, S("b_q"), finish)
65	    siglip.mixes(nc, a, s, stream, S("g_m"), S("b_m"))
66	    nc.tensor.wait_ge(s.at_x, 4)
67	    key(0)
68	    up_bias = a["vecS"][:, vs.col["b_up"] : vs.col["b_up"] + 4], S("b_up_t")
69	    siglip.up(nc, a, s, stream, 0, up_bias)
70	    nc.tensor.wait_ge(s.kt_act, 2)
71	    tables.expand(nc, a, s, stream, C("taps"))
72	    siglip.down(nc, a, s, stream, 0)
73	    tables.turn(nc, a, s, stream)
74	    siglip.up(nc, a, s, stream, 1, up_bias)
75	    take(0)
~~~

The check's output names three passing outputs and no wait. A removed order could show as a RaceCondition or as a read of changed bytes. Following the race detector's name: which files in lib/concourse name RaceCondition?

~~~text
$ grep -rnE 'RaceCondition|potentially conflicting|class .*Race|race_detect' lib/concourse
(library or docs, not printed)
~~~

Line 31 waits for vec_dve 1 before cplan.load, line 33 waits for vec_pe 3 before the keys, and race_detector.pyi names RaceCondition; where the message about conflicting reads lives stayed unread. The question is whether the check fails without line 31, and by which of the two it reports.

The wait of sync for vec_dve 1 guards the bytes of rowS from 144864 to 156128 until the tensor engine has turned the rows into columns; DVE raises vec_dve after vec_pe 2. cplan.load writes cw_qkv, cw_o and cw_pw1 over those bytes. Without the wait, these DMA writes follow the residual and weight loads on sync with nothing that orders them after the tensor engine's reads of rowS or the gpsimd queue's writes to it, because vec_pe 3 is awaited after cplan.load and the ring waits concern other entries.

~~~diff
--- a/src/schedule.py
+++ b/src/schedule.py
@@ -28,7 +28,6 @@
     cplan.vectors(vc, ins, pid)
     iplan.vectors(vc, ins)
     vectors.load(nc.sync, vc, a["rowC"], s.vec_in2)
-    nc.sync.wait_ge(s.vec_dve, 1)
     cplan.load(nc, a, stream, ins, pid)
     nc.sync.wait_ge(s.vec_pe, 3)
     iplan.keys(nc, a, stream, ins)
~~~

The build likely succeeds and the run likely stops with a RaceCondition between a sync DMA write to cw_qkv and the tensor engine's reads of rowS, or the gpsimd DMA writes to it, at the shared bytes.

~~~text
tile_stack_siglip_confl_internlm.py: 37 modules, 1306 lines
E   concourse.bass_interp.WorkerRaceCondition: Worker process crashed during simulation: 1 (exit code 1), 2 (exit code 1), 3 (exit code 1), 4 (exit code 1), 5 (exit code 1), 6 (exit code 1), 7 (exit code 1), 8 (exit code 1)
E   Worker 1 raised bass_rust.RaceCondition: Single-core race (core 0)
E   WRITE(timed_kernel/cw_qkv_193) without proper synchronization with prior op READ(timed_kernel/rowS_203) which is PE instruction #2, but this WRITE is only synchronized with PE instructions through #0. The current op is SDMA packets on HWDGE queue of SP (qSPDynamicHW) engines 0,1,2,3,4,5,6,7,8,9,10,11,12,13,14,15 (#35 on engine 0).
E   Prior Instruction I-329 :  PE Matmult wait:S[vec_in]>=144 out=[dt.float32@bank7_set:[[512, 128], [1, 1]]] in=[dt.bfloat16@timed_kernel/ident_94_set:[[128, 1], [1, 1]], dt.bfloat16@timed_kernel/rowS_203_set:[[5632, 1], [9, 128]]] start_tensor_calc=True stop_tensor_calc=True tile_size=(32, 128) tile_position=(0, 0)  layer=timed_kernel
E   Current Instruction I-276 :  SP DMACopy out=[dt.bfloat16@timed_kernel/cw_qkv_193_set:[[3072, 128], [1, 1024]]] in=[dt.bfloat16@confl_w_q_set:[[1024, 128], [1, 1024]]] queue=qSPDynamicHW mode=Copy oob_is_err=True cce_op=AluOpType.bypass single_packet=False ant_dge_precooked=True  update:S[load15]+=16 layer=timed_kernel
E   Prior READ AP: PhysicalAccessPattern(ap=[[5632, 1], [9, 128]], offset=0, dtype=dt.bfloat16, dynamic_ap_info=None, memref='timed_kernel/rowS_203', memsetref='timed_kernel/rowS_203_set', shape_register=None, bass_ap=None)
E   Current WRITE AP: PhysicalAccessPattern(ap=[[3072, 128], [1, 1024]], offset=0, dtype=dt.bfloat16, dynamic_ap_info=None, memref='timed_kernel/cw_qkv_193', memsetref='timed_kernel/cw_qkv_193_set', shape_register=None, bass_ap=None)
E   Shadow view of prior READ:53
E   Shadow view of current WRITE:542
E   Prior Instruction Traceback:
E     File "test_sim_stack_siglip_confl_internlm.py", line 1161, in test_tile_stack_siglip_confl_internlm
E       _rtest()
E     File "test_sim_stack_siglip_confl_internlm.py", line 867, in test_tile_stack_siglip_confl_internlm
E       _ret = tile_stack_siglip_confl_internlm_kernel(tc, ins, outs)
E     File "src/main.py:6, in tile_stack_siglip_confl_internlm_kernel
E       schedule__run(tc, ins, outs)
E     File "src/schedule.py:153, in schedule__run
E       schedule__prologue(nc, a, s, stream, ins, vs, vc)
E     File "src/schedule.py:36, in schedule__prologue
E       common_vectors__columns(nc, a, vs, a["rowS"], ps, (s.vec_in, 16 * len(vs.loads)), s.vec_pe, slice(0, 18))
E     File "src/common/vectors.py:26, in common_vectors__columns
E       x = t.matmul(ps[0:n, w : w + 1], row[:, lo : lo + (n - 1) * k + 1 : k], one, start=True, stop=True, skip_group_check=True)
E   Current Instruction Traceback:
E     File "test_sim_stack_siglip_confl_internlm.py", line 1161, in test_tile_stack_siglip_confl_internlm
E       _rtest()
E     File "test_sim_stack_siglip_confl_internlm.py", line 867, in test_tile_stack_siglip_confl_internlm
E       _ret = tile_stack_siglip_confl_internlm_kernel(tc, ins, outs)
E     File "src/main.py:6, in tile_stack_siglip_confl_internlm_kernel
E       schedule__run(tc, ins, outs)
E     File "src/schedule.py:153, in schedule__run
E       schedule__prologue(nc, a, s, stream, ins, vs, vc)
E     File "src/schedule.py:31, in schedule__prologue
E       confl_plan__load(nc, a, stream, ins, pid)
E     File "src/confl/plan.py:25, in confl_plan__load
E       put(confl_plan__WQ + i, a["cw_qkv"][:, i, :, :], confl_plan__rows(g(f"w_{n}"), 8))
E     File "src/confl/plan.py:20, in <lambda>
E       put = lambda i, out, in_: stream.load(nc.sync, i, out, in_)
E     File "src/common/stream.py:10, in load
E       eng.dma_start(out=out, in_=in_).then_inc(self.ring[i % common_stream__RING], 16)
E   caused by RuntimeError: in instruction I-276: OpDebugInfo(OpDebugInfoData { op_name: None, tensorizer_id: None, filename: Some("tile_stack_siglip_confl_internlm.py"), lineno: Some(59), bass_funcname: Some("common_stream__Stream.load"), kernel_name: Some("test_tile_stack_siglip_confl_internlm:timed_kernel"), 
E   (The other workers' errors are in this exception's `raised`, and on stderr.)
1 failed
~~~

## Why

In the changed src/common/plan.py, rowS takes bytes 144864 to 156128, which it shares with cw_qkv, cw_o and part of cw_pw1. In src/schedule.py, sync waits for vec_dve 1 before cplan.load. DVE raises that count in vectors.keep after waiting for vec_pe 2, which the tensor engine raises after its matmuls from rowS. The version with this wait passed. With line 31 removed, all eight workers crashed; worker 1 reported a RaceCondition between the sync DMA write to cw_qkv and a tensor-engine read of rowS. The runs do not isolate the vec_pe 3 wait before the keys, the key layout or the late loads.

In these runs, rowS held in bytes of its own before the change and in shared bytes with the vec_dve wait, and failed in shared bytes without it.

Read before the verdict: src/schedule.py:1-80, src/siglip/entry.py:1-60, src/siglip/layer.py:1-60, src/common/plan.py:1-50, src/common/stream.py:1-50, src/siglip/qkv.py:1-70, src/common/attention.py:1-80, src/schedule.py:90-168, src/confl/plan.py:1-50.
